# Will this change to a Trainium2 kernel pass its check?

The kernel runs 3 model parts in a row (falcon3, mt5d, qwen306) on the 8 cores of one Trainium2 chip. It is written with Tile and Bass and kept as a source tree under src/, which a build step joins into one file. The check builds it, runs it in the instruction-level simulator with the race detector on, and compares the outputs with a reference. The source before the change passes.

## The change

~~~diff
--- a/src/falcon3/down.py
+++ b/src/falcon3/down.py
@@ -1,8 +1,8 @@
 from src.common.tokens import pairs
 from src.falcon3.config import MT5
-def move(k, i, b, full):
+def move(k, i, b, full, by_dve=False):
     p = k.f
-    line, copy = (k.V, k.dve.tensor_copy) if i % 2 else (k.A, k.act.copy)
+    line, copy = (k.V, k.dve.tensor_copy) if i % 2 or by_dve else (k.A, k.act.copy)
     line.wait(full)
     part, first = (p.part[0], 0) if i < MT5 else (p.part[1], MT5)
     for at, n in ((0, 24), (24, 8)):
@@ -22,14 +22,13 @@
             mm = matmul(k, i, j)
             if j == 7:
                 move(k, i, k.bank[i], k.P.up(mm))
-def product(k, tiles):
+def product(k, tiles, by_dve=False):
     p = k.f
     for i in tiles:
         k.P.wait(p.bank_free[i % 4])
         for j in range(8):
             mm = matmul(k, i, j)
-        p.tile_in[i] = k.P.up(mm)
-        move(k, i, k.bank[i % 4], p.tile_in[i])
+        move(k, i, k.bank[i % 4], k.P.up(mm), by_dve)
 def send(k):
     k.x.scatter(k.f.part_in[0][:], k.f.part[0][:], "R p S f -> S p R f")
 def send_rest(k, lo, hi):
--- a/src/falcon3/ffn.py
+++ b/src/falcon3/ffn.py
@@ -36,11 +36,13 @@
     p = k.f
     k.V.wait(act_in)
     return k.V.up(k.dve.tensor_tensor(p.hid[:, m, :], p.act[m % 2][:], p.glu[m % 2][:, 1, :], ALU.mult))
-def start(k, t):
+def start(k):
     p = k.f
-    k.P.wait(*p.ffn_in[0])
-    for m in range(7):
-        mm = gate_up(k, m, t, 0)
+    for i in range(2):
+        for t in range(2):
+            k.P.wait(p.ffn_in[0][i])
+            for m in range(7):
+                mm = gate_up(k, m, t, 0, (i,))
     k.P.up(mm)
 def finish(k, behind):
     p, acts = k.f, []
--- a/src/falcon3/plan.py
+++ b/src/falcon3/plan.py
@@ -3,7 +3,6 @@
 EARLY = (F_FRONT, F_FRONT)
 class Plan:
     def __init__(self, a):
-        self.tile_in = {}
         self.ffn_in = {}
         A = a.region("A")
         self.x_rows = A.take("f_x_rows", [128, 2, 2048], BF16, EARLY)
--- a/src/falcon3/reduce.py
+++ b/src/falcon3/reduce.py
@@ -9,8 +9,9 @@
     line.wait(added(k, b, lambda s: p.part_in[i][:, s, :], n, x1))
     copy = k.act.copy if line is k.A else k.dve.tensor_copy
     return line.up(copy(p.y0T[:, lo:hi, :], b[:, 0:n].rearrange("p (i n) -> p i n", n=32)))
-def rows(k, banks):
+def rows(k, banks, after):
     p, c = k.f, k.c
+    k.P.wait(after)
     for h in range(2):
         b = k.bank[banks[h]].bitcast(BF16)
         for j in range(8):
--- a/src/mt5d/ffn.py
+++ b/src/mt5d/ffn.py
@@ -1,36 +1,43 @@
 from src.common.kernel import ACT, ALU
 from src.common.tokens import pairs
 from src.mt5d import qkv
-def hidden(k, m):
-    p = k.m
+def hidden(k):
+    p, acts = k.m, []
     k.P.wait(*p.w_in["gate"], *p.w_in["up"])
-    for i, w in enumerate((p.gate, p.up)):
-        full = qkv.product(k, w[:, :, 128 * m:128 * m + 128], k.bank[m], 192 * i)
-    k.A.wait(qkv.factored(k, p.g[m][:], k.bank[m], 2, full))
-    act = k.A.up(k.act.activation(p.act[m][:], p.g[m][:, 0, :], ACT.Gelu_apprx_tanh))
-    k.V.wait(act)
-    return k.V.up(k.dve.tensor_tensor(p.hid[:, m, :], p.act[m][:], p.g[m][:, 1, :], ALU.mult))
+    for m in range(2):
+        for i, w in enumerate((p.gate, p.up)):
+            full = qkv.product(k, w[:, :, 128 * m:128 * m + 128], k.bank[m], 192 * i)
+        k.A.wait(qkv.factored(k, p.g[m][:], k.bank[m], 2, full))
+        acts.append(k.A.up(k.act.activation(p.act[m][:], p.g[m][:, 0, :], ACT.Gelu_apprx_tanh)))
+    ready = []
+    for m in range(2):
+        k.V.wait(acts[m])
+        ready.append(k.V.up(k.dve.tensor_tensor(p.hid[:, m, :], p.act[m][:], p.g[m][:, 1, :], ALU.mult)))
+    return ready
 def run(k):
     p = k.m
-    ready = [hidden(k, m) for m in range(2)]
+    ready = hidden(k)
     k.P.wait(*p.w_in["down"])
+    b = k.bank[7]
+    for j in range(2):
+        k.P.wait(ready[j])
+        for i in range(6):
+            mm = k.pe.matmul(b[:, 16 * i:16 * i + 16], p.down[:, j, pairs(i)], p.hid[:, j, 0:16], start=i == 0 and j == 0, stop=j == 1,
+                             skip_group_check=True)
+    k.V.wait(k.P.up(mm))
+    k.V.up(k.dve.scalar_tensor_tensor(p.next[:], p.x[:, :, 0:16], k.c.core[:, 1:2], b[:, 0:96].rearrange("p (i n) -> p i n", i=6), ALU.mult, ALU.add))
     for u in range(3):
         b = k.bank[4 + u]
         for i in (2 * u, 2 * u + 1):
             for j in range(2):
-                k.P.wait(ready[j])
                 mm = k.pe.matmul(b[:, 192 * (i % 2):192 * (i % 2) + 192], p.down[:, j, pairs(i)], p.hid[:, j, :],
                                  start=i % 2 == 0 and j == 0, stop=j == 1, skip_group_check=True)
         full = k.P.up(mm)
-        both = b[:, 0:384].rearrange("p (i s n) -> p i s n", i=2, s=8)
-        k.V.wait(full)
-        x = p.x[:, 2 * u:2 * u + 2, 0:16]
-        wide = b[:, 0:384].rearrange("p (i n) -> p i n", i=2)[:, :, 0:16]
-        nxt = k.V.up(k.dve.scalar_tensor_tensor(p.next[:, 2 * u:2 * u + 2, :], x, k.c.core[:, 1:2], wide, ALU.mult, ALU.add))
-        k.A.wait(nxt)
+        line, copy = (k.V, k.dve.tensor_copy) if u == 1 else (k.A, k.act.copy)
+        line.wait(full)
         for i in range(2):
-            part = k.act.copy(p.part[:, :, 2 * u + i, :], both[:, i])
-        part = k.A.up(part)
+            part = copy(p.part[:, :, 2 * u + i, :], b[:, 192 * i:192 * i + 192].rearrange("p (s n) -> p s n", s=8))
+        line.up(part)
 def send_next(k):
     k.x.gather(k.m.next_in[:], k.m.next[:].rearrange("p i n -> p (i n)"), "R p f -> S p R f")
 
--- a/src/mt5d/load.py
+++ b/src/mt5d/load.py
@@ -28,8 +28,4 @@
     memory_columns(k, "cv")
     head_columns(k, "cq")
     head_rows(k, "co")
-def ffn(k):
-    paired(k, "gate", "w_gate")
-    paired(k, "up", "w_up")
-    plain(k, "down", "w_down")
 
--- a/src/schedule.py
+++ b/src/schedule.py
@@ -41,10 +41,6 @@
         warm(k, 4, 11)
     for t in range(2):
         with Section(k):
-            if t == 0:
-                k.w.hold_sent(p.mix[1])
-                k.w.depth = 4
-                load.gate_up(k, 0, "up")
             wo.run(k, t)
         wo.send(k, t)
     with Section(k):
@@ -55,9 +51,10 @@
     wo.send_residual(k)
     with Section(k):
         k.w.hold_sent(p.x1g[1])
+        k.w.depth = 4
+        load.gate_up(k, 0, "up")
         load.gate_up(k, 1)
-        ffn.start(k, 0)
-        ffn.start(k, 1)
+        ffn.start(k)
         for group in (2, 3):
             load.gate_up(k, group)
         load.down(k)
@@ -75,7 +72,7 @@
     with Section(k):
         tables(k, LN_EXP)
         qkv.begin(k, reduce.add_up(k, 0, 4, k.V))
-        down.product(k, (8,))
+        down.product(k, (8,), by_dve=True)
     qkv.send(k)
     with Section(k):
         p.norm.factors(k.bank[5])
@@ -85,7 +82,8 @@
         k.w.hold_sent(p.h)
         m_load.memory(k)
         m_load.memory_columns(k, "ck")
-        m_load.ffn(k)
+        m_load.paired(k, "up", "w_up")
+        m_load.plain(k, "down", "w_down")
         down.product(k, (10, 11))
     with Section(k):
         m_attention.run(k)
@@ -94,11 +92,12 @@
     with Section(k):
         k.w.hold_sent(p.part)
         m_load.cross_attention(k)
+        m_load.paired(k, "gate", "w_gate")
         memory.turn(k, (5, 6, 7, 0, 3))
     with Section(k):
         out.take(k, 4, k.f.y0T[:, 0:6, 0:24])
         p.norm.begin(p.x[:], "mt5d_g_c", p.x_in, p.h)
-        down.product(k, (12,))
+        down.product(k, (12,), by_dve=True)
         q_attention.zeros(k)
     qkv.send(k)
     with Section(k):
@@ -119,11 +118,11 @@
         q_load.front(k, "v")
         q_load.values(k, 0, 1)
         down.product(k, (13,))
-        k.turner.run(k, 5, (5, 6, 7))
+        k.turner.run(k, 7, (5, 6, 7))
     with Section(k):
         out.take(k, 5, p.x[:])
         p.norm.begin(p.x[:], "mt5d_g_m", p.x_in, p.h)
-        down.product(k, (14,))
+        down.product(k, (14,), by_dve=True)
     qkv.send(k)
     with Section(k):
         p.norm.factors(k.bank[1])
@@ -134,7 +133,7 @@
     with Section(k):
         k.w.hold_sent(p.h)
         q_load.values(k, 1, 6)
-        k.turner.run(k, 6, (5, 6, 7))
+        k.turner.run(k, 6, (4, 5, 6))
     with Section(k):
         m_ffn.run(k)
     m_ffn.send_next(k)
@@ -146,10 +145,11 @@
         k.w.hold_sent(k.m.next)
         q_load.values(k, 6, 8)
         q_load.rest(k)
-        warm(k, 5, 2)
-        k.turner.run(k, 5, (0, 1, 2, 3))
-        reduce.add_up(k, 1, 7, k.V)
+        k.turner.run(k, 3, (0, 1, 2))
+        reduce.rows(k, (5, 6), reduce.add_up(k, 1, 3, k.V))
+    reduce.send(k)
     k.is_first = k.sp_rank == 0
+    reduce.store(k)
     with Section(k):
         q_qkv.take_x(k, 4)
         warm(k, 7, 4)
@@ -163,10 +163,8 @@
     q_ffn.send(k, p.sum1, p.part[0])
     with Section(k):
         m_reduce.run(k, (3, 4))
-        reduce.rows(k, (0, 1))
+        warm(k, 7, 4)
     m_reduce.send(k)
-    reduce.send(k)
-    reduce.store(k)
     with Section(k):
         p.x_in = q_ffn.total(k, p.sum1, 5, p.x, p.x0)
         p.norm.begin(p.x[:], "qwen306_g_m", p.x_in, p.h)
~~~

## Review

The diff moves reduce.rows, reduce.send and reduce.store earlier in src/schedule.py, shifts the loads of gate and up, and renumbers banks of k.turner.run. Which sections, banks and tokens surround these places in the schedule before the change, from line 100 on?

~~~text
$ cat -n src/schedule.py | sed -n '100,179p'
100	        p.norm.begin(p.x[:], "mt5d_g_c", p.x_in, p.h)
101	        down.product(k, (12,))
102	        q_attention.zeros(k)
103	    qkv.send(k)
104	    with Section(k):
105	        p.norm.factors(k.bank[5])
106	        memory.keys(k, (1, 2))
107	    qkv.send_factors(k)
108	    down.send_rest(k, 6, 12)
109	    with Section(k):
110	        k.w.hold_sent(p.h)
111	        q_load.keys(k, 0, 8)
112	        q_load.front(k, "qk")
113	    with Section(k):
114	        cross.run(k)
115	        out.parts(k, "wco", (4, 5, 6))
116	    out.send(k)
117	    with Section(k):
118	        k.w.hold_sent(p.part)
119	        q_load.front(k, "v")
120	        q_load.values(k, 0, 1)
121	        down.product(k, (13,))
122	        k.turner.run(k, 5, (5, 6, 7))
123	    with Section(k):
124	        out.take(k, 5, p.x[:])
125	        p.norm.begin(p.x[:], "mt5d_g_m", p.x_in, p.h)
126	        down.product(k, (14,))
127	    qkv.send(k)
128	    with Section(k):
129	        p.norm.factors(k.bank[1])
130	        tables(k, GELU)
131	        down.product(k, (15,))
132	    qkv.send_factors(k)
133	    down.send_rest(k, 12, 16)
134	    with Section(k):
135	        k.w.hold_sent(p.h)
136	        q_load.values(k, 1, 6)
137	        k.turner.run(k, 6, (5, 6, 7))
138	    with Section(k):
139	        m_ffn.run(k)
140	    m_ffn.send_next(k)
141	    out.send(k)
142	def qwen306(k):
143	    p = k.q
144	    with Section(k):
145	        tables(k, LN_EXP)
146	        k.w.hold_sent(k.m.next)
147	        q_load.values(k, 6, 8)
148	        q_load.rest(k)
149	        warm(k, 5, 2)
150	        k.turner.run(k, 5, (0, 1, 2, 3))
151	        reduce.add_up(k, 1, 7, k.V)
152	    k.is_first = k.sp_rank == 0
153	    with Section(k):
154	        q_qkv.take_x(k, 4)
155	        warm(k, 7, 4)
156	        q_qkv.turn(k, *q_qkv.project(k, 5))
157	        warm(k, 7, 5)
158	        full, s2 = q_attention.scores(k)
159	        done = q_attention.rows(k, full, s2)
160	        warm(k, 5, 7)
161	        q_attention.mixed(k, done)
162	        q_ffn.parts(k, p.wo, p.mix, 2, 2, p.part[0], p.mix_in, p.w_in["wo"])
163	    q_ffn.send(k, p.sum1, p.part[0])
164	    with Section(k):
165	        m_reduce.run(k, (3, 4))
166	        reduce.rows(k, (0, 1))
167	    m_reduce.send(k)
168	    reduce.send(k)
169	    reduce.store(k)
170	    with Section(k):
171	        p.x_in = q_ffn.total(k, p.sum1, 5, p.x, p.x0)
172	        p.norm.begin(p.x[:], "qwen306_g_m", p.x_in, p.h)
173	        warm(k, 7, 3)
174	        factor = p.norm.factors(k.bank[6])
175	        tables(k, SILU)
176	    with Section(k):
177	        hid = q_ffn.hidden(k, factor, 0)
178	    with Section(k):
179	        q_ffn.parts(k, p.down, p.hid, 3, 2, p.part[1], hid, p.w_in["down"])
~~~

Lines 142 to 169 of src/schedule.py show reduce.send and reduce.store issued after m_reduce.send; the change puts them around k.is_first of line 152. Lines before 100 were not shown. The diff passes a token into reduce.rows. In src/falcon3/reduce.py, what do rows, send and store wait on and read, and does store depend on k.is_first?

~~~text
$ cat -n src/falcon3/reduce.py | sed -n '1,60p'
1	from src.common.arena import BF16
2	from src.common.products import added
3	from src.falcon3.config import MT5, OUT
4	def add_up(k, i, bank, line):
5	    p = k.f
6	    lo, hi = ((0, MT5), (MT5, OUT))[i]
7	    n, b = 32 * (hi - lo), k.bank[bank]
8	    x1 = p.x1_own[:].rearrange("p r f -> p (r f)")[:, 32 * lo:32 * hi]
9	    line.wait(added(k, b, lambda s: p.part_in[i][:, s, :], n, x1))
10	    copy = k.act.copy if line is k.A else k.dve.tensor_copy
11	    return line.up(copy(p.y0T[:, lo:hi, :], b[:, 0:n].rearrange("p (i n) -> p i n", n=32)))
12	def rows(k, banks):
13	    p, c = k.f, k.c
14	    for h in range(2):
15	        b = k.bank[banks[h]].bitcast(BF16)
16	        for j in range(8):
17	            full = k.pe.transpose(b[0:32, 128 * j:128 * j + 128], p.y0T[:, 8 * h + j, :], c.ident[:])
18	        src = b[0:32, 0:1024].rearrange("p (c m n) -> p c m n", c=4, m=2)
19	        dst = p.y0r[:, 1024 * h:1024 * h + 1024].rearrange("p (c n m) -> p c m n", c=4, m=2)
20	        line, copy = (k.A, k.act.copy) if h else (k.V, k.dve.tensor_copy)
21	        line.wait(k.P.up(full))
22	        line.up(copy(dst, src))
23	def send(k):
24	    k.x.to_first(k.y0_all[:, :], lambda r: k.y0_all[32 * r:32 * r + 32, :], k.f.y0r[:])
25	def store(k):
26	    got = k.y0_all[:, :].rearrange("(r j) d -> r j d", r=8)
27	    k.sp.dma_start(out=k.outs[0][0:192, :].rearrange("(r j) d -> r j d", r=8), in_=got[:, 0:24, :], cond=k.is_first)
28	    k.sp.dma_start(out=k.outs[0][192:256, :].rearrange("(r j) d -> r j d", r=8), in_=got[:, 24:32, :], cond=k.is_first)
~~~

In src/falcon3/reduce.py, lines 15 to 22, rows reads p.y0T through PE (line 21 makes V or A wait for PE), and k.is_first is only the cond of the two sp DMAs. Which lines define Section, to_first, is_first, hold_sent, y0_all, turner and tile_in?

~~~text
$ grep -rnE 'class |def to_first|is_first|def hold_sent|y0_all|y0r|tile_in|y0T|def wait|def gather|def scatter' src
src/schedule.py:99:        out.take(k, 4, k.f.y0T[:, 0:6, 0:24])
src/schedule.py:152:    k.is_first = k.sp_rank == 0
src/schedule.py:196:    k.x = Exchange(k, 23, [t[:] for t in into] + [t[:, :] for t in (k.y0_all, k.y1_all)])
src/qwen306/plan.py:3:class Plan:
src/qwen306/cache.py:2:class Turner:
src/common/arena.py:11:class Arena:
src/common/arena.py:35:class Region:
src/common/lines.py:1:class Counter:
src/common/lines.py:13:class Line(Counter):
src/common/lines.py:23:    def wait(self, *marks):
src/common/lines.py:32:class Engine:
src/common/lines.py:44:class Section:
src/common/stream.py:3:class Stream:
src/common/stream.py:21:    def hold_sent(self, tensor):
src/common/stream.py:29:class Batch:
src/common/consts.py:16:class Consts:
src/common/exchange.py:10:class Exchange:
src/common/exchange.py:25:    def gather(self, dst, src, pattern, late=False):
src/common/exchange.py:27:    def scatter(self, dst, src, pattern):
src/common/exchange.py:29:    def to_first(self, dst, slot, src):
src/common/norms.py:14:class Columns:
src/common/kernel.py:10:class Kernel:
src/common/kernel.py:23:        self.y0_all = nc.dram_tensor("y0_all", [256, 2048], BF16)
src/mt5d/reduce.py:19:    k.sp.dma_start(out=k.outs[1][:, :], in_=k.y1_all[:, :], cond=k.is_first)
src/mt5d/plan.py:3:class Plan:
src/mt5d/qkv.py:5:    p.norm.begin(k.f.y0T[:, 0:6, 0:24], "mt5d_g_a", y0, p.h)
src/build.py:43:class Module:
src/build.py:112:            self.edit(n.lineno, line.index(n.name.encode(), line.index(b"class " if isinstance(n, ast.ClassDef) else b"def ", n.col_offset) + 4), n.name, self.prefix + n.name)
src/falcon3/down.py:31:        p.tile_in[i] = k.P.up(mm)
src/falcon3/down.py:32:        move(k, i, k.bank[i % 4], p.tile_in[i])
src/falcon3/reduce.py:11:    return line.up(copy(p.y0T[:, lo:hi, :], b[:, 0:n].rearrange("p (i n) -> p i n", n=32)))
src/falcon3/reduce.py:17:            full = k.pe.transpose(b[0:32, 128 * j:128 * j + 128], p.y0T[:, 8 * h + j, :], c.ident[:])
src/falcon3/reduce.py:19:        dst = p.y0r[:, 1024 * h:1024 * h + 1024].rearrange("p (c n m) -> p c m n", c=4, m=2)
src/falcon3/reduce.py:24:    k.x.to_first(k.y0_all[:, :], lambda r: k.y0_all[32 * r:32 * r + 32, :], k.f.y0r[:])
src/falcon3/reduce.py:26:    got = k.y0_all[:, :].rearrange("(r j) d -> r j d", r=8)
src/falcon3/reduce.py:27:    k.sp.dma_start(out=k.outs[0][0:192, :].rearrange("(r j) d -> r j d", r=8), in_=got[:, 0:24, :], cond=k.is_first)
src/falcon3/reduce.py:28:    k.sp.dma_start(out=k.outs[0][192:256, :].rearrange("(r j) d -> r j d", r=8), in_=got[:, 24:32, :], cond=k.is_first)
src/falcon3/plan.py:4:class Plan:
src/falcon3/plan.py:6:        self.tile_in = {}
src/falcon3/plan.py:53:        self.y0T = Y.take("f_y0T", [128, 16, 32], BF16, (F_DOWN, Q_OUT))
(41 lines in all)
~~~

Section, to_first and hold_sent are defined in src/common/lines.py, src/common/exchange.py and src/common/stream.py; 40 of 41 lines were printed and the reads of tile_in among them are in down.py line 32. Section stands at src/common/lines.py line 44. What do wait, up and Section do?

~~~text
$ cat -n src/common/lines.py | sed -n '1,80p'
1	class Counter:
2	    def __init__(self, k, name):
3	        self.k, self.sem, self.n, self.base, self.clocks = k, k.tc.alloc_semaphore(name), 0, 0, {}
4	        k.counters.append(self)
5	    def up(self, ins, by=1, line=None):
6	        ins.then_inc(self.sem, by)
7	        self.n += by
8	        self.clocks[self.n] = dict(line.seen)
9	        return self, self.n
10	def implies(mark, other):
11	    (who, n), (c, m) = mark, other
12	    return n >= m if who is c else who.clocks[n].get(c, 0) >= m
13	class Line(Counter):
14	    def __init__(self, k, eng, name):
15	        super().__init__(k, name)
16	        self.eng, self.seen, self.name, self.open = eng, {}, name, set()
17	    def up(self, ins):
18	        mark = super().up(ins, 1, self)
19	        for touched in self.open:
20	            self.k.section.touch(mark, *touched)
21	        self.open = set()
22	        return mark
23	    def wait(self, *marks):
24	        for m in marks:
25	            if m is None:
26	                continue
27	            who, n = m
28	            if n > who.base and n > self.seen.get(who, 0):
29	                self.eng.wait_ge(who.sem, n - who.base)
30	                for c, v in (*who.clocks[n].items(), (who, n)):
31	                    self.seen[c] = max(v, self.seen.get(c, 0))
32	class Engine:
33	    def __init__(self, line):
34	        self.line = line
35	    def __getattr__(self, name):
36	        method, line = getattr(self.line.eng, name), self.line
37	        def call(*args, **kw):
38	            named = (("out" if i == 0 else "", a) for i, a in enumerate(args))
39	            for key, a in (*named, *kw.items()):
40	                if hasattr(a, "tensor"):
41	                    line.open.add((a.tensor.name, key in ("out", "accum_out")))
42	            return method(*args, **kw)
43	        return call
44	class Section:
45	    def __init__(self, k):
46	        self.k, self.done, self.last = k, {}, {}
47	    def __enter__(self):
48	        for c in self.k.counters:
49	            c.base = c.n
50	        self.body = self.k.tc.tile_critical(done=self.done)
51	        self.body.__enter__()
52	        self.k.section = self
53	        return self
54	    def touch(self, mark, name, writes):
55	        who, n = mark
56	        self.last.setdefault((name, writes), {})[who] = n
57	    def marks(self, name):
58	        found = dict(self.last.get((name, True), {}))
59	        if not (found and name in self.k.arena.constants):
60	            for who, n in self.last.get((name, False), {}).items():
61	                found[who] = max(n, found.get(who, 0))
62	        found = list(found.items())
63	        return [m for m in found if not any(implies(o, m) for o in found if o is not m)]
64	    def __exit__(self, *exc):
65	        if exc[0] is None:
66	            for c in self.k.counters:
67	                if c.n > c.base:
68	                    self.done[c.sem, c.n - c.base] = []
69	                assert not getattr(c, "open", None), f"{c.name}: no mark behind the uses of {c.open}"
70	            for name in dict.fromkeys(name for name, _ in self.last):
71	                for who, n in self.marks(name):
72	                    self.done.setdefault((who.sem, n - who.base), []).append(self.k.arena.tensors[name][:])
73	        self.k.section = None
74	        return self.body.__exit__(*exc)
~~~

In src/common/lines.py, lines 44 to 74, a Section hands Tile the last count of each counter it raised and, for each tensor it touched, one or more semaphore counts from the marks of its last uses, and wait at lines 23 to 31 skips marks of earlier sections. Some hazards are y0r's bytes, banks of turner and rows, the order of start flags in gate_up, and stream loads moved between sections. Turner stands at src/qwen306/cache.py line 2. Which banks, marks and counts does it keep from one section to the next?

~~~text
$ cat -n src/qwen306/cache.py | sed -n '1,40p'
1	from src.common.arena import BF16
2	class Turner:
3	    def __init__(self, k):
4	        self.next = 0
5	    def run(self, k, count, banks):
6	        p, free = k.q, {}
7	        for i in range(count):
8	            b, bank = self.next, banks[i % len(banks)]
9	            self.next += 1
10	            ps = k.bank[bank].bitcast(BF16)
11	            k.P.wait(free.get(bank), p.w_in["k_rows"][b // 2])
12	            for t in range(4):
13	                full = k.pe.transpose(ps[:, 128 * t:128 * t + 128], p.k_rows[:, b, t, :], k.c.ident[:])
14	            line, copy = (k.A, k.act.copy) if b % 5 in (1, 3) else (k.V, k.dve.tensor_copy)
15	            line.wait(k.P.up(full))
16	            free[bank] = line.up(copy(p.kT[:, b, :], ps[:, 0:512]))
17	        return list(free.values())
~~~

Lines 5 to 16 of src/qwen306/cache.py show free is a fresh dict in each run, next counts on across runs, and PE waits on free before it takes a bank again within a run; 7, 6 and 3 sum to 16, as 5, 6 and 5 did. The byte hazard is next: y0r is written earlier now. In src/falcon3/plan.py, where y0T stands at line 53, where are y0r, part, gate, up and mix placed, and until which phase?

~~~text
$ cat -n src/falcon3/plan.py | sed -n '1,64p'
1	from src.common.arena import BF16, F32
2	from src.common.stages import F_ATT, F_DOWN, F_FFN, F_FFN2, F_FRONT, F_WO, F_WO2, M_CO, M_FFN, M_MID, M_OUT, M_QKV, M_SELF, Q_FFN, Q_OUT
3	EARLY = (F_FRONT, F_FRONT)
4	class Plan:
5	    def __init__(self, a):
6	        self.tile_in = {}
7	        self.ffn_in = {}
8	        A = a.region("A")
9	        self.x_rows = A.take("f_x_rows", [128, 2, 2048], BF16, EARLY)
10	        self.xT = A.take("f_xT", [128, 16, 256], BF16, EARLY)
11	        self.wq, self.wk, self.wv = (A.take(f"f_w{n}", [128, 16, 256], BF16, EARLY) for n in "qkv")
12	        self.wo = A.take("f_wo", [128, 16, 256], BF16, (F_FRONT, F_WO2))
13	        B = a.region("B0"), a.region("B1")
14	        self.gate, self.up = ([r.take(f"f_{n}{g}", [128, 4, 1024], BF16, (F_FRONT, F_FFN)) for g in range(4)] for r, n in zip(B, ("gate", "up")))
15	        self.down = a.region("C").take("f_down", [128, 8, 2048], BF16, (F_FFN, M_CO))
16	        E = a.region("E")
17	        self.mix_all = [E.take(f"f_mix_all{t}", [128, 8, 256], BF16, (F_ATT, F_WO2)) for t in range(2)]
18	        self.x1_all = [E.take(f"f_x1_all{t}", [128, 8, 256], BF16, (F_WO, F_FFN2)) for t in range(2)]
19	        self.x1_own = E.take("f_x1_own", [128, 8, 64], BF16, (F_WO2, Q_FFN))
20	        self.ssq_all = E.take("f_ssq_all", [8, 256], F32, (F_WO, F_FFN))
21	        self.part_in = [a.region(r, at).take(f"f_part_in{i}", [128, 8, n], BF16, live) for i, (r, at, n, live) in enumerate((
22	            ("E", 0, 192, (F_DOWN, M_QKV)), ("A", 40, 320, (M_CO, Q_FFN))))]
23	        self.part = [a.region("E", 8 + 3 * i).take(f"f_part{i}", [128, 8, n], BF16, (F_DOWN, last)) for i, (n, last) in enumerate((
24	            (192, M_SELF), (320, Q_FFN)))]
25	        self.junk = a.region("E", 8).take("f_junk", [128, 2048], BF16, EARLY)
26	        S = a.region("S", 0, 8)
27	        self.q, self.k, self.v = (S.take(f"f_{n}", [128, 2, 256], BF16, (F_FRONT, F_ATT)) for n in "qkv")
28	        self.mix = [S.take(f"f_mix{t}", [128, 256], BF16, (F_ATT, F_WO2)) for t in range(2)]
29	        self.x_ownT = S.take("f_x_ownT", [128, 2, 256], BF16, (F_FRONT, F_WO2))
30	        self.rbc = S.take("f_rbc", [128, 256], F32, (F_FRONT, F_FFN2))
31	        self.small = S.take("f_small", [128, 16], F32, (F_FRONT, F_FFN))
32	        F = a.region("S", 8, 9)
33	        self.t1, self.t2 = (F.take(f"f_t{i}", [128, 2, 256], F32, EARLY) for i in (1, 2))
34	        self.cos, self.sin = (F.take(f"f_{n}", [128, 256], F32, EARLY) for n in ("cos", "sin"))
35	        self.cos_rows, self.sin_rows = (F.take(f"f_{n}_rows", [128, 2, 128], BF16, EARLY) for n in ("cos", "sin"))
36	        self.diag = F.take("f_diag", [128, 2, 128], F32, EARLY)
37	        self.gain, self.gain_raw = F.take("f_gain", [128, 16], F32, EARLY), F.take("f_gain_raw", [128, 16], BF16, EARLY)
38	        W = a.region("S", 8, 8)
39	        self.x1f = [W.take(f"f_x1f{t}", [128, 2, 128], F32, (F_WO, F_FFN)) for t in range(2)]
40	        self.x1g = [W.take(f"f_x1g{t}", [128, 256], BF16, (F_WO, F_FFN)) for t in range(2)]
41	        self.sq = [W.take(f"f_sq{t}", [128, 256], BF16, (F_WO, F_WO2)) for t in range(2)]
42	        self.x1b = W.take("f_x1b", [128, 8, 64], BF16, (F_WO, F_FFN))
43	        self.ssq = W.take("f_ssq", [1, 256], F32, (F_WO, F_FFN))
44	        self.diag2 = W.take("f_diag2", [128, 2, 128], F32, (F_WO, F_FFN))
45	        T = a.region("S", 17, 4)
46	        self.p = [T.take(f"f_p{t}", [128, 256], BF16, (F_ATT, F_ATT)) for t in range(2)]
47	        self.pT = [T.take(f"f_pT{t}", [128, 2, 128], BF16, (F_ATT, F_ATT)) for t in range(2)]
48	        self.x_own = a.region("S", 19).take("f_x_own", [128, 2, 256], BF16, (F_FRONT, F_ATT))
49	        self.hid = a.region("S", 0).take("f_hid", [128, 8, 256], BF16, (F_FFN, M_CO))
50	        self.act = [a.region("S", 4 + 3 * t).take(f"f_act{t}", [128, 256], F32, (F_FFN, F_FFN2)) for t in range(2)]
51	        self.glu = [a.region("S", 16 + 2 * t).take(f"f_glu{t}", [128, 2, 256], F32, (F_FFN, F_FFN2)) for t in range(2)]
52	        Y = a.region("S", 8, 5)
53	        self.y0T = Y.take("f_y0T", [128, 16, 32], BF16, (F_DOWN, Q_OUT))
54	        self.y0r = Y.take("f_y0r", [32, 2048], BF16, (M_OUT, Q_OUT))
~~~

Line 54 of src/falcon3/plan.py places y0r behind y0T in region S from offset 8, live from M_OUT to Q_OUT; gate and up are live from F_FRONT to F_FFN. Whether M_OUT covers the earlier section stays open. The diff reverses the loops of start over t and the halves i; in src/falcon3/ffn.py, how do gate_up's PSUM start flags, banks and later waits depend on that order?

~~~text
$ cat -n src/falcon3/ffn.py | sed -n '1,66p'
1	from src.common import norms
2	from src.common.kernel import ACT, ALU
3	from src.falcon3.config import DIM
4	def factor_columns(k):
5	    p = k.f
6	    b = k.bank[7]
7	    for t in range(2):
8	        mm = k.pe.matmul(b[:, 256 + t:257 + t], p.ssq_all[:, 128 * t:128 * t + 128], k.c.ones_f[0:8, 0:1], start=True, stop=True)
9	    p.factors_in = norms.rsqrt(k, p.small[:, 12:14], b[:, 256:258], DIM, k.P.up(mm))
10	def factor_rows(k):
11	    p, rows = k.f, []
12	    for t in range(2):
13	        k.P.wait(*rows)
14	        rows.append(norms.across(k, p.rbc[:, 128 * t:128 * t + 128], p.small[:, 12 + t:13 + t], p.diag2, k.bank[7], t, p.factors_in))
15	    return rows
16	def gate_up(k, m, t, group, which=(0, 1)):
17	    p = k.f
18	    for i in which:
19	        w = (p.gate, p.up)[i][group]
20	        out = k.bank[m][:, 256 * i + 128 * t:256 * i + 128 * t + 128]
21	        for j in range(4 * group, 4 * group + 4):
22	            mm = k.pe.matmul(out, w[:, j % 4, 128 * m:128 * m + 128], p.x1_all[t][:, j // 2, 128 * (j % 2):128 * (j % 2) + 128],
23	                             start=i == 0 and j == 0 and t == 0, stop=j == 15, skip_group_check=True)
24	    return mm
25	def unit(k, m, full):
26	    p = k.f
27	    g, act = p.glu[m % 2], p.act[m % 2]
28	    last = p.hid_in[m - 2] if m >= 2 else None
29	    k.V.wait(full, *p.rows, last)
30	    scaled = k.V.up(k.dve.tensor_tensor(g[:], k.bank[m][:].rearrange("p (i n) -> p i n", i=2),
31	                                        p.rbc[:].unsqueeze(1).to_broadcast([128, 2, 256]), ALU.mult))
32	    k.A.wait(scaled, last)
33	    p.bank_free[m] = scaled
34	    return k.A.up(k.act.activation(act[:], g[:, 0, :], ACT.Silu))
35	def close(k, m, act_in):
36	    p = k.f
37	    k.V.wait(act_in)
38	    return k.V.up(k.dve.tensor_tensor(p.hid[:, m, :], p.act[m % 2][:], p.glu[m % 2][:, 1, :], ALU.mult))
39	def start(k, t):
40	    p = k.f
41	    k.P.wait(*p.ffn_in[0])
42	    for m in range(7):
43	        mm = gate_up(k, m, t, 0)
44	    k.P.up(mm)
45	def finish(k, behind):
46	    p, acts = k.f, []
47	    p.hid_in, p.bank_free = [], {}
48	    factor_columns(k)
49	    for i in range(2):
50	        k.P.wait(p.ffn_in[1][i])
51	        for m in range(7):
52	            for t in range(2):
53	                gate_up(k, m, t, 1, (i,))
54	    p.rows = factor_rows(k)
55	    behind()
56	    k.P.wait(*p.rows)
57	    for group in range(2):
58	        for t in range(2):
59	            gate_up(k, 7, t, group)
60	    for group in (2, 3):
61	        k.P.wait(*p.ffn_in[group])
62	        for m in range(8):
63	            gate_up(k, m, 0, group)
64	            mm = gate_up(k, m, 1, group)
65	            if group == 3:
66	                acts.append(unit(k, m, k.P.up(mm)))
~~~

In src/falcon3/ffn.py, line 23 sets start only for i 0, j 0, t 0, which stays each bank's first matmul; stops lie at j 15. Open: whether ffn_in of group 0 has gate before up, and who else owns y0r's bytes in the earlier section. Which lines fill ffn_in, place tiles in region S, or name M_OUT and its neighbours?

~~~text
$ grep -rnE 'ffn_in\[[^]]*\] *=|ffn_in\.|M_OUT|region\("S", [89]|region\("S", 1[0-2]|region\("S", [0-7]\)|depth|"m_(gate|up|down|next|part)|m_\{n\}|region\(self|def region|def take|range\([0-9]+\)$' src
src/schedule.py:17:        k.w.depth = 6
src/schedule.py:46:                k.w.depth = 4
src/qwen306/ffn.py:4:def parts(k, w, src, depth, bank, out, after, loaded):
src/qwen306/ffn.py:7:    k.A.wait(columns(k, b, w, src, 8, depth, 16))
src/qwen306/qkv.py:4:def take_x(k, bank):
src/common/stages.py:1:F_FRONT, F_ATT, F_WO, F_WO2, F_FFN, F_FFN2, F_DOWN, F_DOWN2 = range(8)
src/common/stages.py:2:M_QKV, M_SELF, M_MID, M_CROSS, M_CO, M_FFN, M_OUT = range(8, 15)
src/common/products.py:4:def columns(k, bank, w, src, tiles, depth, tokens, how=pairs, at=0):
src/common/products.py:6:        for j in range(depth):
src/common/products.py:8:                             start=at == 0 and i == 0 and j == 0, stop=j == depth - 1, skip_group_check=True)
src/common/arena.py:29:    def region(self, name, at=0.0, size=None):
src/common/arena.py:38:    def take(self, name, shape, dtype, live):
src/common/stream.py:7:        self.depth, self.marks, self.held = 4, [], []
src/common/stream.py:11:        if len(self.marks) >= self.depth:
src/common/stream.py:12:            self.line.wait(self.marks[-self.depth])
src/mt5d/plan.py:2:from src.common.stages import F_DOWN, F_DOWN2, F_FFN2, F_FRONT, M_CO, M_CROSS, M_FFN, M_OUT, M_QKV, M_SELF, Q_ATT, Q_QKV
src/mt5d/plan.py:17:        self.gate = B.take("m_gate", [128, 6, 256], BF16, (F_FFN2, M_FFN))
src/mt5d/plan.py:18:        self.up = B.take("m_up", [128, 6, 256], BF16, (F_FFN2, M_FFN))
src/mt5d/plan.py:19:        self.down = B.take("m_down", [128, 2, 768], BF16, (F_FFN2, M_FFN))
src/mt5d/plan.py:22:        self.part_in = B.take("m_part_in", [128, 8, 144], BF16, (M_SELF, Q_ATT))
src/mt5d/plan.py:23:        self.next_in = B.take("m_next_in", [128, 8, 96], BF16, (M_FFN, Q_QKV))
src/mt5d/plan.py:24:        self.part = B.take("m_part", [128, 8, 6, 24], BF16, (M_SELF, Q_ATT))
src/mt5d/plan.py:25:        self.next = B.take("m_next", [128, 6, 16], BF16, (M_FFN, Q_ATT))
src/mt5d/plan.py:29:        self.y1T = B.take("m_y1T", [128, 6, 24], BF16, (M_OUT, Q_ATT))
src/mt5d/plan.py:30:        self.y1r = B.take("m_y1r", [24, 768], BF16, (M_OUT, Q_ATT))
src/mt5d/out.py:23:def take(k, bank, x):
src/falcon3/plan.py:2:from src.common.stages import F_ATT, F_DOWN, F_FFN, F_FFN2, F_FRONT, F_WO, F_WO2, M_CO, M_FFN, M_MID, M_OUT, M_QKV, M_SELF, Q_FFN, Q_OUT
src/falcon3/plan.py:32:        F = a.region("S", 8, 9)
src/falcon3/plan.py:38:        W = a.region("S", 8, 8)
src/falcon3/plan.py:49:        self.hid = a.region("S", 0).take("f_hid", [128, 8, 256], BF16, (F_FFN, M_CO))
src/falcon3/plan.py:52:        Y = a.region("S", 8, 5)
src/falcon3/plan.py:54:        self.y0r = Y.take("f_y0r", [32, 2048], BF16, (M_OUT, Q_OUT))
src/falcon3/load.py:39:        p.ffn_in.setdefault(group, []).append(k.w.load(w, *paired(k, w[:], "falcon3_w_" + n, 2 * group, 2 * group + 2)))
~~~

src/falcon3/load.py line 39 appends to the group's list, so gate then up holds if gate loads first, still unread in src/schedule.py before line 100; depth and held sit in src/common/stream.py; m_gate and m_up end with M_FFN. Send order across cores is open. In src/common/exchange.py, which semaphore, engine and index does each gather or to_first use, and does moving y0 earlier change whose count a wait can meet?

~~~text
$ cat -n src/common/exchange.py | sed -n '1,75p'
1	from concourse import mybir
2	from concourse.libnrt import ArmIdentity, get_dma_mask_from_physical
3	ARMS = 128
4	def core_of(arm, rank):
5	    first = int(arm) - int(arm) % 8
6	    chip = [ArmIdentity(first + q, n=ARMS) for q in range(8)]
7	    return next(a.pa for a in chip if a.logical % 8 == rank)
8	def route(arm, source, target):
9	    return get_dma_mask_from_physical(core_of(arm, source).phys, core_of(arm, target).phys)
10	class Exchange:
11	    def __init__(self, k, sems, shared):
12	        self.tc = k.tc
13	        self.block = k.tc.collective(replica_groups=[list(range(8))], sems=sems, shared_outs=shared)
14	        self.cc = self.block.__enter__()
15	        self.free = list(self.cc.sems)
16	    def send(self, dst, src, late, **pattern):
17	        sem = self.free.pop(0)
18	        arrival = sem, self.cc.remote_dma_broadcast_einops(dst, src, remote_sem=sem, **pattern), dst
19	        if late:
20	            return arrival
21	        self.arrive(arrival)
22	    def arrive(self, arrival, block=False):
23	        sem, inc, dst = arrival
24	        self.cc.wait_inc(sem, inc, acquire=[dst], block_collective=block)
25	    def gather(self, dst, src, pattern, late=False):
26	        return self.send(dst, src, late, repeat=pattern)
27	    def scatter(self, dst, src, pattern):
28	        self.send(dst, src, False, rearrange=pattern)
29	    def to_first(self, dst, slot, src):
30	        sem = self.free.pop(0)
31	        for arm in self.tc.SwitchCoreId([mybir.EngineType.Pool], n=ARMS):
32	            rank, target = arm.logical % 8, core_of(arm, 0)
33	            self.cc.remote_dma(slot(rank), src, remote_sem=sem, pid=target.pnc, routing_id=target.rid,
34	                               dma_engine_mask=route(arm, rank, 0))
35	            if rank == 0:
36	                self.cc.wait_inc(sem, sum(route(arm, r, 0).bit_count() for r in range(8)), acquire=[dst])
37	    def close(self):
38	        self.block.__exit__(None, None, None)
~~~

In src/common/exchange.py, lines 16 to 36, each send or to_first pops a semaphore of its own, and lines 35 and 36 call wait_inc on that of y0 under rank 0; the count hazard closes there. Open stay load order, depth, the dropped hold of mix and the sections' banks. In src/schedule.py, where is gate of group 0 loaded, which sections end with warm, and what shares sections with the moved loads?

~~~text
$ cat -n src/schedule.py | sed -n '10,89p'
10	LN_EXP, SILU, GELU = "natural_log_exp_and_others", "silu_and_others", "gelu_apprx_tanh_and_others"
11	def tables(k, name):
12	    k.act.preload_act_table_set(name)
13	def falcon3(k):
14	    p = k.f
15	    with Section(k):
16	        tables(k, LN_EXP)
17	        k.w.depth = 6
18	        load.x(k)
19	        k.c.make(k)
20	        load.gain(k)
21	        load.turn_rows(k)
22	        k.c.load(k)
23	        k.rank = k.pool.partition_id()
24	        load.own_x(k)
25	        k.c.load_core(k)
26	        load.qkv(k)
27	        k.sp_rank = k.sp.partition_id()
28	        k.head = k.sp_rank % m_config.ACTIVE
29	        load.wo(k)
30	        load.gate_up(k, 0, "gate")
31	        k.c.make_rest(k)
32	        front.run(k, attention.start)
33	        warm(k, 7, 2)
34	        attention.first(k)
35	    attention.send(k, 0)
36	    with Section(k):
37	        attention.second(k)
38	    attention.send(k, 1)
39	    with Section(k):
40	        front.own_x(k)
41	        warm(k, 4, 11)
42	    for t in range(2):
43	        with Section(k):
44	            if t == 0:
45	                k.w.hold_sent(p.mix[1])
46	                k.w.depth = 4
47	                load.gate_up(k, 0, "up")
48	            wo.run(k, t)
49	        wo.send(k, t)
50	    with Section(k):
51	        wo.squares(k)
52	        wo.residual(k)
53	        warm(k, 4, 14)
54	    wo.send_squares(k)
55	    wo.send_residual(k)
56	    with Section(k):
57	        k.w.hold_sent(p.x1g[1])
58	        load.gate_up(k, 1)
59	        ffn.start(k, 0)
60	        ffn.start(k, 1)
61	        for group in (2, 3):
62	            load.gate_up(k, group)
63	        load.down(k)
64	        ffn.finish(k, lambda: tables(k, SILU))
65	        down.first(k)
66	        down.product(k, (4, 5))
67	    down.send(k)
68	def mt5d(k):
69	    p = k.m
70	    with Section(k):
71	        k.w.hold_sent(k.f.part[0])
72	        m_load.self_attention(k)
73	        qkv.masks(k)
74	        down.product(k, (6, 7))
75	    with Section(k):
76	        tables(k, LN_EXP)
77	        qkv.begin(k, reduce.add_up(k, 0, 4, k.V))
78	        down.product(k, (8,))
79	    qkv.send(k)
80	    with Section(k):
81	        p.norm.factors(k.bank[5])
82	        down.product(k, (9,))
83	    qkv.send_factors(k)
84	    with Section(k):
85	        k.w.hold_sent(p.h)
86	        m_load.memory(k)
87	        m_load.memory_columns(k, "ck")
88	        m_load.ffn(k)
89	        down.product(k, (10, 11))
~~~

The depth and hold hazards come from src/common/stream.py lines 7, 11, 12 and 21, which the two printed greps showed between them. In that file, which engine issues a load, what does it wait on, and what marks does it leave for Tile and for later readers?

~~~text
$ cat -n src/common/stream.py | sed -n '1,60p'
1	from src.common.lines import Counter
2	DEPTH = 6
3	class Stream:
4	    def __init__(self, k):
5	        self.k, self.line = k, k.S
6	        self.slots = [Counter(k, f"w{i}") for i in range(DEPTH)]
7	        self.depth, self.marks, self.held = 4, [], []
8	    def load(self, tensor, dst, src):
9	        slot = self.slots[len(self.marks) % DEPTH]
10	        self.line.wait((slot, slot.n))
11	        if len(self.marks) >= self.depth:
12	            self.line.wait(self.marks[-self.depth])
13	        mark = slot.up(self.line.eng.dma_start(out=dst, in_=src), 16, self.line)
14	        self.marks.append(mark)
15	        for touched in ((tensor.name, True), *self.held):
16	            self.k.section.touch(mark, *touched)
17	        self.held = []
18	        return mark
19	    def hold(self, *marks):
20	        self.line.wait(*marks)
21	    def hold_sent(self, tensor):
22	        sp = self.line.eng
23	        sp.clobber_nop([sp.lower_ap(tensor[:])])
24	        self.held.append((tensor.name, True))
25	    def hold_for(self, *tensors):
26	        sp = self.line.eng
27	        sp.keepalive_nop([sp.lower_ap(t[:]) for t in tensors])
28	        self.held += [(t.name, False) for t in tensors]
29	class Batch:
30	    def __init__(self, k, name, line):
31	        self.k, self.count, self.tensors, self.line = k, Counter(k, name), set(), line
32	    def load(self, tensor, dst, src):
33	        self.count.up(self.line.eng.dma_start(out=dst, in_=src), 16, self.line)
34	        self.tensors.add(tensor.name)
35	    def close(self):
36	        mark = (self.count, self.count.n)
37	        for name in self.tensors:
38	            self.k.section.touch(mark, name, True)
39	        return mark
~~~

In src/schedule.py, line 30 loads gate of group 0 before up, so indices agree; lines 41 and 53 already end sections with warm. In src/common/stream.py, lines 9 to 18, each slot waits its own count and the load marks its tensor. y0r's bytes remain: in src/common/arena.py, lines 11 to 38, how are overlapping lifetimes refused, and is a later owner's first write ordered behind the earlier owner?

~~~text
$ cat -n src/common/arena.py | sed -n '1,60p'
1	from concourse import mybir
2	KIB = 1024
3	REGIONS = {"K": 7, "A": 48, "B0": 32, "B1": 32, "C": 32, "D": 15, "E": 18, "S": 21, "X": 2.5}
4	F32, BF16 = mybir.dt.float32, mybir.dt.bfloat16
5	SIZE = {F32: 4, BF16: 2}
6	def row_bytes(shape, dtype):
7	    size = SIZE[dtype]
8	    for n in shape[1:]:
9	        size *= n
10	    return size
11	class Arena:
12	    def __init__(self, nc):
13	        self.nc, self.total = nc, int(sum(REGIONS.values()) * KIB)
14	        self.base = -(-nc._sbuf_addr_for_side(None) // 32) * 32
15	        self.slab = nc.alloc_sbuf_tensor("slab", [128, self.total], mybir.dt.uint8)
16	        self.taken, self.constants = [], set()
17	        self.bank = [nc.alloc_psum_tensor(f"bank{i}", [128, 512], F32) for i in range(8)]
18	        self.tensors = {b.name: b for b in self.bank}
19	    def place(self, name, shape, dtype, at, live):
20	        end = at + row_bytes(shape, dtype)
21	        assert at % 32 == 0 and end <= self.total, (name, at, end)
22	        for other, lo, hi, span in self.taken:
23	            apart = at >= hi or end <= lo or live[0] > span[1] or span[0] > live[1]
24	            assert apart, f"{name} {at}..{end} {live} meets {other} {lo}..{hi} {span}"
25	        self.taken.append((name, at, end, live))
26	        t = self.nc.alloc_sbuf_tensor_at(name, list(shape), dtype, offset=self.base + at)
27	        self.tensors[t.name] = t
28	        return t
29	    def region(self, name, at=0.0, size=None):
30	        names = list(REGIONS)
31	        start = int(sum(REGIONS[n] for n in names[:names.index(name)]) * KIB)
32	        end = start + int(REGIONS[name] * KIB)
33	        at = start + int(at * KIB)
34	        return Region(self, at, end if size is None else at + int(size * KIB))
35	class Region:
36	    def __init__(self, arena, at, end):
37	        self.arena, self.at, self.end = arena, at, end
38	    def take(self, name, shape, dtype, live):
39	        t = self.arena.place(name, shape, dtype, self.at, live)
40	        self.at += -(-row_bytes(shape, dtype) // 32) * 32
41	        assert self.at <= self.end, f"{name}: region over by {self.at - self.end}"
42	        return t
~~~

src/common/arena.py, lines 19 to 27, refuses two tensors with shared bytes and overlapping phases, but its lines do not show how a later owner's first write is ordered; that order rests on the Section marks and Tile. No listing showed Tile's own ordering, move's bank_free, factored, warm's body or src/mt5d/load.py, so these stay open. Does the whole check accept the changed kernel?

## Verdict

1. The change moves y0's rows, send and store earlier, splits loads, reverses start's loops, and moves copies and turner counts.
2. start: src/falcon3/ffn.py line 23 starts a bank at i 0, t 0, j 0, still first. src/schedule.py line 30 loads gate before up, and src/falcon3/load.py line 39 appends in that order, so index i matches. Up now loads within start's section, so its wait is live.
3. rows: src/falcon3/reduce.py lines 14 to 22 read y0T on PE; add_up writes it at line 11. Separate sections ordered this before; the mark passed as after does now. Banks 5 and 6 are apart from turner's 0 to 2 and add_up's 3.
4. turner: src/qwen306/cache.py lines 6 to 16 use a fresh free per run; 7 + 6 + 3 = 16, as 5 + 6 + 5.
5. Sends: src/common/exchange.py lines 17 and 30 pop one semaphore each, so order changes no count.
6. y0r: live from M_OUT, after M_FFN; src/common/arena.py lines 22 to 24 refuse overlap. V and A marks reach Tile through src/common/lines.py lines 54 to 72. The weightiest risk is the earlier write over an earlier owner; Tile likely orders it, which was not read.
7. Open: src/mt5d/load.py, move's bank_free, factored and warm's body. Their weight is small, so a pass is likely.

Forecast: passes.

## The check

~~~text
tile_stack_falcon3_mt5d_qwen306.py: 41 modules, 1692 lines
Relative error of output 0 in the simulator: 4.502e-03
Relative error of output 1 in the simulator: 7.270e-03
Relative error of output 2 in the simulator: 7.448e-03
1 passed
~~~

## What the pass rests on

The check passed with relative errors of 4.502e-03, 7.270e-03 and 7.448e-03, so the changed kernel is accepted. The wait on after in rows, which the diff adds to src/falcon3/reduce.py, alone orders PE's reads of y0T behind add_up's copy in that section, on the lines read. Where do the messages RaceCondition and potentially conflicting arise?

~~~text
$ grep -rnE 'RaceCondition|potentially conflicting|uninitialized' lib/concourse
(library or docs, not printed)
~~~

The grep pointed to lib/concourse/race_detector.pyi lines 41 to 54 and 141 for the detector, and named check_uninitialized_reads as a separate switch in lib/concourse/bass_interp_rust.pyi at line 453; it did not show when an access is judged. In lib/concourse/race_detector.pyi, does the detector report an unordered pair only at the second access?

~~~text
$ cat -n lib/concourse/race_detector.pyi | sed -n '41,118p'
(library or docs, not printed)
~~~

The wait to remove is the one the diff adds to rows. Where does k.P.wait(after) stand in src/falcon3/reduce.py, and who calls rows with which token?

~~~text
$ grep -rnE 'wait\(after\)|reduce\.rows|def rows' src
src/schedule.py:149:        reduce.rows(k, (5, 6), reduce.add_up(k, 1, 3, k.V))
src/qwen306/attention.py:22:def rows(k, full, s2):
src/qwen306/ffn.py:28:def rows(k, total_in, banks):
src/common/softmax.py:3:    k.V.wait(after)
src/common/softmax.py:8:    k.A.wait(after)
src/common/softmax.py:11:    k.V.wait(after)
src/common/softmax.py:17:    line.wait(after)
src/common/norms.py:3:    k.A.wait(after)
src/common/norms.py:8:    k.V.wait(after)
src/common/norms.py:21:        k.V.wait(after)
src/falcon3/reduce.py:12:def rows(k, banks, after):
src/falcon3/reduce.py:14:    k.P.wait(after)
~~~

The lines of lib/concourse/race_detector.pyi shown do not say when an unordered pair is judged; they do count it as a conflict when two engines touch the same PSUM bank in the same quadrant of 32 partitions without an order, but banks 3, 5 and 6 are distinct here. The grep showed k.P.wait(after) once in src/falcon3/reduce.py, at line 14, and one caller, at src/schedule.py line 149. Without that wait, which message ends the run?

In src/falcon3/reduce.py, line 14, k.P.wait(after) holds PE until V has copied the second group of y0T tiles out of bank 3. Both lie in one Section, and no other wait in the printed lines holds PE behind this copy. Without it PE starts its transposes right behind add_up's matmuls, and the one at j 6 of h 0 reads y0T columns that V has likely not yet written. Those bytes held earlier tensors, such as f_x1f in region S.

~~~diff
--- a/src/falcon3/reduce.py
+++ b/src/falcon3/reduce.py
@@ -11,7 +11,6 @@
     return line.up(copy(p.y0T[:, lo:hi, :], b[:, 0:n].rearrange("p (i n) -> p i n", n=32)))
 def rows(k, banks, after):
     p, c = k.f, k.c
-    k.P.wait(after)
     for h in range(2):
         b = k.bank[banks[h]].bitcast(BF16)
         for j in range(8):
~~~

The build should succeed and the simulator should stop: most likely a bad read of y0T by a PE transpose, reported as potentially conflicting with an older tensor; less likely a RaceCondition between PE and V on y0T.

~~~text
tile_stack_falcon3_mt5d_qwen306.py: 41 modules, 1691 lines
E   concourse.bass_interp.WorkerRaceCondition: Worker process crashed during simulation: 1 (exit code 1), 2 (exit code 1), 3 (exit code 1), 4 (exit code 1), 5 (exit code 1), 6 (exit code 1), 7 (exit code 1), 8 (exit code 1)
E   Worker 1 raised bass_rust.RaceCondition: Single-core race (core 0)
E   READ(timed_kernel/f_y0T_171) without proper synchronization with prior op WRITE(timed_kernel/f_y0T_171) which is DVE instruction #152, but this READ is only synchronized with DVE instructions through #149.
E   Prior Instruction I-2517 : DVE TensorCopy wait:S[pe]>=125 out=[dt.bfloat16@timed_kernel/f_y0T_171_set+192:[[512, 128], [1, 320]]] in=[dt.float32@bank3_set:[[512, 128], [1, 320]]]  update:S[dve]++1 layer=timed_kernel
E   Current Instruction I-2524 :  PE Matmult out=[dt.bfloat16@bank5_set+768:[[1024, 32], [1, 128]]] in=[dt.bfloat16@timed_kernel/c_ident_96_set:[[128, 128], [1, 128]], dt.bfloat16@timed_kernel/f_y0T_171_set+192:[[512, 128], [1, 32]]] start_tensor_calc=True stop_tensor_calc=True is_transpose=True tile_size=(128, 32) tile_position=(0, 0)  layer=timed_kernel
E   Prior WRITE AP: PhysicalAccessPattern(ap=[[512, 128], [1, 320]], offset=192, dtype=dt.bfloat16, dynamic_ap_info=None, memref='timed_kernel/f_y0T_171', memsetref='timed_kernel/f_y0T_171_set', shape_register=None, bass_ap=None)
E   Current READ AP: PhysicalAccessPattern(ap=[[512, 128], [1, 32]], offset=192, dtype=dt.bfloat16, dynamic_ap_info=None, memref='timed_kernel/f_y0T_171', memsetref='timed_kernel/f_y0T_171_set', shape_register=None, bass_ap=None)
E   Shadow view of prior WRITE:1549
E   Shadow view of current READ:1550
E   Prior Instruction Traceback:
E     File "test_sim_stack_falcon3_mt5d_qwen306.py", line 1161, in test_tile_stack_falcon3_mt5d_qwen306
E       _rtest()
E     File "test_sim_stack_falcon3_mt5d_qwen306.py", line 867, in test_tile_stack_falcon3_mt5d_qwen306
E       _ret = tile_stack_falcon3_mt5d_qwen306_kernel(tc, ins, outs)
E     File "src/main.py:6, in tile_stack_falcon3_mt5d_qwen306_kernel
E       schedule__run(tc, ins, outs)
E     File "src/schedule.py:198, in schedule__run
E       schedule__qwen306(k)
E     File "src/schedule.py:149, in schedule__qwen306
E       falcon3_reduce__rows(k, (5, 6), falcon3_reduce__add_up(k, 1, 3, k.V))
E     File "src/falcon3/reduce.py:11, in falcon3_reduce__add_up
E       return line.up(copy(p.y0T[:, lo:hi, :], b[:, 0:n].rearrange("p (i n) -> p i n", n=32)))
E     File "src/common/lines.py:42, in call
E       return method(*args, **kw)
E   Current Instruction Traceback:
E     File "test_sim_stack_falcon3_mt5d_qwen306.py", line 1161, in test_tile_stack_falcon3_mt5d_qwen306
E       _rtest()
E     File "test_sim_stack_falcon3_mt5d_qwen306.py", line 867, in test_tile_stack_falcon3_mt5d_qwen306
E       _ret = tile_stack_falcon3_mt5d_qwen306_kernel(tc, ins, outs)
E     File "src/main.py:6, in tile_stack_falcon3_mt5d_qwen306_kernel
E       schedule__run(tc, ins, outs)
E     File "src/schedule.py:198, in schedule__run
E       schedule__qwen306(k)
E     File "src/schedule.py:149, in schedule__qwen306
E       falcon3_reduce__rows(k, (5, 6), falcon3_reduce__add_up(k, 1, 3, k.V))
E     File "src/falcon3/reduce.py:17, in falcon3_reduce__rows
E       full = k.pe.transpose(b[0:32, 128 * j:128 * j + 128], p.y0T[:, 8 * h + j, :], c.ident[:])
E     File "src/common/lines.py:42, in call
E       return method(*args, **kw)
E   caused by RuntimeError: in instruction I-2524: OpDebugInfo(OpDebugInfoData { op_name: None, tensorizer_id: None, filename: Some("tile_stack_falcon3_mt5d_qwen306.py"), lineno: Some(88), bass_funcname: Some("common_lines__Engine.__getattr__.<locals>.call"), kernel_name: Some("test_tile_stack_falcon3_mt5d_qwen306:timed_kernel"), 
E   (The other workers' errors are in this exception's `raised`, and on stderr.)
1 failed
~~~

## Why

In the changed src/schedule.py, line 149 runs add_up and rows in one Section. DVE copies bank3 into y0T from tile 6 on, and k.P.wait(after) in src/falcon3/reduce.py, line 14, holds PE's transposes behind that copy; with it the check passed. Taking out that wait alone gave a RaceCondition: PE's read of y0T at offset 192, the transpose for h 0, j 6, was synchronized with DVE only through #149, while the copy was #152. The runs do not isolate the diff's other edits.

The verdict held, but the forecast for the run without the wait ranked a potentially conflicting read first; the message was a RaceCondition.

The reads of y0T by rows held with add_up in a separate, earlier Section, and in one Section with PE's wait on add_up's mark; they failed in one Section without that wait.

Read before the verdict: src/schedule.py:100-179, src/falcon3/reduce.py:1-60, src/common/lines.py:1-80, src/qwen306/cache.py:1-40, src/falcon3/plan.py:1-64, src/falcon3/ffn.py:1-66, src/common/exchange.py:1-75, src/schedule.py:10-89, src/common/stream.py:1-60, src/common/arena.py:1-60.
